# Will this change to a Trainium2 kernel pass its check?

The kernel runs 3 model parts in a row (pe, gru, lumina) on the 8 cores of one Trainium2 chip. It is written with Tile and Bass and kept as a source tree under src/, which a build step joins into one file. The check builds it, runs it in the instruction-level simulator with the race detector on, and compares the outputs with a reference. The source before the change passes.

## The change

~~~diff
--- a/src/gru/section.py
+++ b/src/gru/section.py
@@ -39,12 +39,13 @@
             recur.turn_state(nc, a, t, k, s, step, "on")
             down_e(nc, a, t, s, e, 2 if step + 1 < c.STEPS else 0)
         out.last(nc, a, t, s)
-        s.pb.wait(nc.sync, 6)
-        tk |= l_load.gate_up(nc, t, ins, stream)
-        tk["lw_o"] = []
+        tk |= {"lw_o": [], "lw_gu": []}
         for part in range(3):
             s.dn.wait(nc.sync, part + 1)
             tk["lw_o"] += l_load.w_o(nc, t, ins, stream, part)
+            if part < 2:
+                s.hm.wait(nc.sync, 2 * part + 3)
+                tk["lw_gu"].append(l_load.gate_up(nc, t, ins, stream, part))
         s.dn.wait(nc.sync, 4)
         tk |= l_load.rows(nc, t, every, stream)
         recur.store_rest(nc, a, t, s, 0)
--- a/src/lumina/load.py
+++ b/src/lumina/load.py
@@ -22,13 +22,10 @@
     return k
 def mlp_down(nc, t, ins, stream):
     return {"lw_down": [stream.load(nc.sync, t["lw_down"][:, :, :], ins["lumina_w_down"].rearrange("(c p) n -> p c n", p=128))]}
-def gate_up(nc, t, ins, stream):
-    k = {"lw_gu": []}
-    for m in range(2):
-        for name, src in (("lw_gate", "lumina_w_gate"), ("lw_up", "lumina_w_up")):
-            w = ins[src].rearrange("(c p) n -> p c n", p=128)
-            k["lw_gu"].append(stream.load(nc.sync, t[name][:, 6 * m : 6 * m + 6, :], w[:, 6 * m : 6 * m + 6, :]))
-    return k
+def gate_up(nc, t, ins, stream, i):
+    name, m = ("gate", "up")[i % 2], i // 2
+    w = ins["lumina_w_" + name].rearrange("(c p) n -> p c n", p=128)
+    return stream.load(nc.sync, t["lw_" + name][:, 6 * m : 6 * m + 6, :], w[:, 6 * m : 6 * m + 6, :])
 def w_o(nc, t, ins, stream, part):
     w = ins["lumina_w_o"].rearrange("(s d) n -> d s n", d=192)
     if part < 2:
--- a/src/lumina/sections.py
+++ b/src/lumina/sections.py
@@ -1,7 +1,7 @@
 from src.common.sems import Sems, close
 from src.common.warm import warm
 from src.lumina import attention, ln, load, mlp, proj, qkv
-def attend(tc, a, t, k, stream, tk):
+def attend(tc, a, t, k, ins, stream, tk):
     nc = tc.nc
     s = Sems(tc, "la", own="sd fin", pe="pj pv ms st2 po", act="q0 lr rs ex ln rc", dve="h2 on vs sq qg tt ro")
     done = {}
@@ -18,6 +18,8 @@
         for h in range(3):
             attention.weigh(nc, a, t, s, h)
         warm(nc, a, t, 18)
+        s.pj.wait(nc.sync, 1)
+        tk["lw_gu"] += [load.gate_up(nc, t, ins, stream, i) for i in (2, 3)]
         nc.scalar.preload_act_table_set("natural_log_exp_and_others")
         for j in range(3):
             qkv.add_bias(nc, a, t, s, j)
--- a/src/schedule.py
+++ b/src/schedule.py
@@ -54,7 +54,7 @@
     to_first(tc, pe_out.sends_e(t, y0[1]) + gru_out.sends(t, y1), [y0[1][:, :], y1[:, :]], "y1")
     flag = l_true_max.load_flag(nc, t)
     def before_heads():
-        sections.attend(tc, a, t, k, stream, tk)
+        sections.attend(tc, a, t, k, ins, stream, tk)
         l_true_max.again(tc, a, t, k, flag)
     exchange.scatter(tc, [(t["lrecv"][:, :, :, :], t["lsend"][:, :, :, :])], "R p S n i -> S p R n i", before_heads)
     sections.project(tc, a, t, k, stream, tk)
~~~

## Review

The change moves the lw_gate and lw_up loads out of one block behind pb 6 into two loads behind hm waits in src/gru/section.py and two behind pj in src/lumina/sections.py. What do lines 1 to 70 of src/gru/section.py show of semaphores, queues and order around these loads?

~~~text
$ cat -n src/gru/section.py | sed -n '1,70p'
1	from src.common.sems import Sems, close
2	from src.common.warm import warm
3	from src.gru import config as c
4	from src.gru import drive, load, out, recur
5	from src.lumina import fold, ln
6	from src.lumina import load as l_load
7	from src.pe import mlp
8	FREES = (5, 11, 17, 19)
9	def section(tc, a, t, k, ins, stream, tk, every):
10	    nc = tc.nc
11	    s = Sems(tc, "g", own="ho fin", pe="pb pt pr pz pn pe pl dn fm ht bt", act="r z n hl da", dve="dv h t1 t2 zh om on hm yp yl fy y st fi fo hr",
12	             pool="kp rs rv rp")
13	    done = {}
14	    a.used.clear()
15	    with tc.tile_critical(name="gru", done=done):
16	        tk["gxl"] = load.last_rows(nc, t, stream)
17	        e = iter(range(mlp.M))
18	        for b in range(3):
19	            drive.all_rows(nc, a, t, s, stream, tk, b)
20	        drive.first_state(nc, a, t, k, s, stream, tk)
21	        for b in range(3, 6):
22	            drive.all_rows(nc, a, t, s, stream, tk, b)
23	        down_e(nc, a, t, s, e, 5)
24	        for gate in (0, 2, 1):
25	            drive.share(nc, a, t, s, stream, tk, 0, gate)
26	        for step in range(c.STEPS):
27	            for gate in (0, 2, 1):
28	                recur.state_share(nc, a, t, s, stream, tk, step, gate)
29	            if step + 1 < c.STEPS:
30	                drive.share(nc, a, t, s, stream, tk, step + 1, 0)
31	                down_e(nc, a, t, s, e, 1)
32	                drive.share(nc, a, t, s, stream, tk, step + 1, 2)
33	                warm(nc, a, t, 1)
34	            else:
35	                out.early(nc, a, t, s, stream, tk)
36	            recur.turn_state(nc, a, t, k, s, step, "zh")
37	            if step + 1 < c.STEPS:
38	                drive.share(nc, a, t, s, stream, tk, step + 1, 1)
39	            recur.turn_state(nc, a, t, k, s, step, "on")
40	            down_e(nc, a, t, s, e, 2 if step + 1 < c.STEPS else 0)
41	        out.last(nc, a, t, s)
42	        s.pb.wait(nc.sync, 6)
43	        tk |= l_load.gate_up(nc, t, ins, stream)
44	        tk["lw_o"] = []
45	        for part in range(3):
46	            s.dn.wait(nc.sync, part + 1)
47	            tk["lw_o"] += l_load.w_o(nc, t, ins, stream, part)
48	        s.dn.wait(nc.sync, 4)
49	        tk |= l_load.rows(nc, t, every, stream)
50	        recur.store_rest(nc, a, t, s, 0)
51	        for b in (1, 3, 5):
52	            drive.store_all(nc, a, t, s, b)
53	        for step in range(c.STEPS):
54	            recur.gates(nc, a, t, s, step)
55	            recur.store_rest(nc, a, t, s, step + 1)
56	        for ticket in tk["gh0"]:
57	            stream.need(nc.vector, ticket)
58	        s.h.up(nc.vector.tensor_copy(t["gh"][:, :], t["gh0"][:, :]))
59	        recur.store_main(nc, a, t, s, 0)
60	        for b in (0, 2, 4):
61	            drive.store_all(nc, a, t, s, b)
62	        for step in range(c.STEPS):
63	            recur.products(nc, a, t, s, step)
64	            recur.store_main(nc, a, t, s, step + 1)
65	        out.add_last(nc, a, t, s)
66	        s.yl.wait(nc.vector, 1)
67	        ln.stats(nc, t, s, t["gyl"][:, :])
68	        out.add_early(nc, a, t, s)
69	        down_e(nc, a, t, s, e, 5)
70	        ln.mix(nc, a, t, k, s, 2)
~~~

These lines show that the old loads stood behind pb 6 on nc.sync at line 42, and that hm, pb, dn are semaphores of section g. The hazards in view are lw_gate and lw_up overlaying live GRU tiles, the counts hm 3, 5 and pj 1 being too weak, a wait cycle of sync against dn or hm, and ticket order in lw_gu. Which lines of src/ place, load, read or wait for lw_gate, lw_up and the ticket list lw_gu?

~~~text
$ grep -rnE 'lw_g|lw_up|lw_"|gate_up' src
src/gru/section.py:43:        tk |= l_load.gate_up(nc, t, ins, stream)
src/lumina/mlp.py:8:        for ticket in tk["lw_gu"]:
src/lumina/mlp.py:10:    for i, name in enumerate(("lw_gate", "lw_up")):
src/lumina/plan.py:32:    "lw_gate": ("B", 0, (128, 12, 512), BF),
src/lumina/plan.py:33:    "lw_up": ("B", 12288, (128, 12, 512), BF),
src/lumina/load.py:25:def gate_up(nc, t, ins, stream):
src/lumina/load.py:26:    k = {"lw_gu": []}
src/lumina/load.py:28:        for name, src in (("lw_gate", "lumina_w_gate"), ("lw_up", "lumina_w_up")):
src/lumina/load.py:30:            k["lw_gu"].append(stream.load(nc.sync, t[name][:, 6 * m : 6 * m + 6, :], w[:, 6 * m : 6 * m + 6, :]))
~~~

The printed head of src/gru/section.py names hm among the dve semaphores of section g. Which lines of src/ raise or wait on hm, dn, pb and pj, and on which engines?

~~~text
$ grep -rnE 's\.(hm|dn|pb|pj)\b' src
src/pe/proj.py:34:    s.pj.up(last)
src/pe/mlp.py:30:    s.dn.up(last)
src/pe/mlp.py:35:    s.dn.wait(nc.vector, i + 1)
src/pe/front.py:114:        s.pj.wait(nc.sync, 7)
src/pe/ln_m.py:21:    s.pj.wait(nc.vector, READY[own, n])
src/pe/back.py:47:        s.pj.wait(nc.sync, 3)
src/pe/qkv.py:53:        s.pj.up(last)
src/pe/qkv.py:57:    s.pj.wait(nc.scalar, count(turns, "pe", "KQ", m))
src/gru/drive.py:17:        s.hm.wait(pe, 1)
src/gru/drive.py:22:    s.pb.up(last)
src/gru/drive.py:28:        s.pb.wait(nc.scalar, b + 1)
src/gru/drive.py:31:        s.pb.wait(nc.vector, b + 1)
src/gru/recur.py:12:        s.hm.wait(pe, step + 1)
src/gru/recur.py:59:        s.hm.up(nc.vector.tensor_copy(t["ghT"][:, n, 0:4, :], cut(a.bank(3, 128))))
src/gru/recur.py:64:        s.hm.up(nc.vector.tensor_copy(t["glast"][:, 0:4, 16:32], cut(a.bank(3, 128))[:, :, 0:16]))
src/gru/recur.py:75:    s.hm.wait(nc.gpsimd, n + 1)
src/gru/section.py:42:        s.pb.wait(nc.sync, 6)
src/gru/section.py:46:            s.dn.wait(nc.sync, part + 1)
src/gru/section.py:48:        s.dn.wait(nc.sync, 4)
src/gru/section.py:82:        s.dn.up(mlp.spread_e(nc, a, t, stream, tk))
src/gru/section.py:86:        s.dn.wait(nc.vector, len(FREES) + 1)
src/gru/section.py:95:            s.dn.up(last)
src/gru/out.py:16:    s.hm.wait(nc.tensor, c.STEPS + 1)
src/lumina/proj.py:18:    s.pj.up(last)
src/lumina/proj.py:24:    s.pj.wait(v, 1)
src/lumina/qkv.py:13:    s.pj.up(last)
src/lumina/qkv.py:26:    s.pj.wait(nc.scalar, j + 1)
~~~

The B region holds lw_gate and lw_up by lines 32 and 33 of src/lumina/plan.py. Which other tiles of src/ does a plan place in B, and at what offsets?

~~~text
$ grep -rnE '\("B",|"B"' src
src/pe/front.py:31:            elif op == "B":
src/pe/front.py:53:            elif op == "B":
src/pe/plan.py:13:    "w_up0": ("B", 0, (128, 8, 2048), BF),
src/pe/plan.py:14:    "w_up1": ("B", 32768, (128, 8, 2048), BF),
src/gru/plan.py:3:    "w_in": ("B", 0, (128, 6, 2304), BF),
src/gru/plan.py:4:    "w_back": ("B", 27648, (128, 6, 2304), BF),
src/gru/plan.py:5:    "gw_o": ("B", 55296, (128, 6, 768), BF),
src/common/arena.py:6:REGIONS = {"A": (0, 65536), "B": (65536, 65536), "C": (131072, 16384), "D": (147456, 65344)}
src/lumina/plan.py:32:    "lw_gate": ("B", 0, (128, 12, 512), BF),
src/lumina/plan.py:33:    "lw_up": ("B", 12288, (128, 12, 512), BF),
src/lumina/plan.py:54:    "lln": ("B", 59392, (128, 768), F32),
src/lumina/plan.py:61:    "lmodh": ("B", 27648, (128, 384), F32),
src/lumina/plan.py:62:    "lh2": ("B", 29184, (128, 384), BF),
src/lumina/plan.py:63:    "lh2_own": ("B", 29952, (128, 12, 32), BF),
src/lumina/plan.py:64:    "lh2_all": ("B", 30720, (128, 8, 12, 32), BF),
src/lumina/plan.py:65:    "lsg": ("B", 36864, (128, 4, 256), F32),
src/lumina/plan.py:66:    "lhid": ("B", 40960, (128, 4, 256), BF),
src/lumina/plan.py:67:    "lps0": ("B", 43008, (128, 1536), BF),
src/lumina/plan.py:68:    "lps1": ("B", 46080, (128, 1536), BF),
src/lumina/plan.py:69:    "lpr": ("B", 49152, (128, 2, 1536), BF),
src/lumina/plan.py:70:    "lout": ("B", 55296, (128, 2, 1536), BF),
src/lumina/plan.py:71:    "ly": ("B", 64512, (128, 384), BF),
~~~

The grep shows recur.py raising hm at lines 59 and 64 and waiting at lines 12 and 75. What do all lines of src/gru/recur.py read and write around those increments, and on which engines?

~~~text
$ cat -n src/gru/recur.py | sed -n '1,80p'
1	from concourse import mybir
2	from src.gru import config as c
3	from src.gru.drive import N, R, Z, rows, turn
4	AF = mybir.ActivationFunctionType
5	ALU = mybir.AluOpType
6	def state_share(nc, a, t, s, stream, tk, step, gate):
7	    pe = nc.tensor
8	    if step == 0 and gate == 0:
9	        for ticket in tk["w_back"]:
10	            stream.need(pe, ticket)
11	    if gate == 0:
12	        s.hm.wait(pe, step + 1)
13	        s.hl.wait(pe, 2 * step + 2)
14	    at = c.D * gate
15	    for q in range(c.K):
16	        for g in range(c.FOLD):
17	            out = a.bank(gate, c.W, rows(g), at=c.W if gate == 2 else 0)
18	            last = pe.matmul(out, lhsT=t["ghT"][:, step, q, :], rhs=t["w_back"][:, q, at + c.W * g : at + c.W * g + c.W],
19	                             start=gate == 2 and q == 0, stop=q == c.K - 1, skip_group_check=True)
20	    (s.pr, s.pz, s.pn)[gate].up(last)
21	def gates(nc, a, t, s, step):
22	    s.pr.wait(nc.scalar, step + 1)
23	    s.t1.wait(nc.scalar, step)
24	    s.r.up(nc.scalar.activation(t["gr"][:, :], a.bank(R, c.W), AF.Sigmoid))
25	    s.pz.wait(nc.scalar, step + 1)
26	    s.om.wait(nc.scalar, step)
27	    s.z.up(nc.scalar.activation(t["gz"][:, :], a.bank(Z, c.W), AF.Sigmoid))
28	    s.t2.wait(nc.scalar, step + 1)
29	    s.on.wait(nc.scalar, step)
30	    s.n.up(nc.scalar.activation(t["gn"][:, :], t["gt"][:, :], AF.Tanh))
31	def products(nc, a, t, s, step):
32	    v = nc.vector
33	    s.r.wait(v, step + 1)
34	    s.pn.wait(v, step + 1)
35	    s.n.wait(v, step)
36	    s.t1.up(v.tensor_tensor(out=t["gt"][:, :], in0=a.bank(N, c.W, at=c.W), in1=t["gr"][:, :], op=ALU.mult))
37	    s.t1.wait(v, step + 1)
38	    s.t2.up(v.tensor_tensor(out=t["gt"][:, :], in0=a.bank(N, c.W), in1=t["gt"][:, :], op=ALU.add))
39	    s.z.wait(v, step + 1)
40	    s.h.wait(v, step + 1)
41	    s.pt.wait(v, step + 1)
42	    s.zh.up(v.tensor_tensor(out=t["gzh"][:, :], in0=t["gz"][:, :], in1=t["gh"][:, :], op=ALU.mult))
43	    s.om.up(v.tensor_scalar(t["gom"][:, :], t["gz"][:, :], -1.0, 1.0, ALU.mult, ALU.add))
44	    s.n.wait(v, step + 1)
45	    s.om.wait(v, step + 1)
46	    s.on.up(v.tensor_tensor(out=t["gon"][:, :], in0=t["gom"][:, :], in1=t["gn"][:, :], op=ALU.mult))
47	def turn_state(nc, a, t, k, s, step, which):
48	    if which == "zh":
49	        s.zh.wait(nc.tensor, step + 1)
50	        turn(nc, a, t["gzh"], k, True, False)
51	    else:
52	        s.on.wait(nc.tensor, step + 1)
53	        s.pt.up(turn(nc, a, t["gon"], k, False, True))
54	def cut(x):
55	    return x.rearrange("p (g i) -> p g i", g=c.FOLD)
56	def store_main(nc, a, t, s, n):
57	    s.pt.wait(nc.vector, n + 1)
58	    if n < c.STEPS:
59	        s.hm.up(nc.vector.tensor_copy(t["ghT"][:, n, 0:4, :], cut(a.bank(3, 128))))
60	        if n:
61	            s.on.wait(nc.vector, n)
62	            s.h.up(nc.vector.tensor_tensor(out=t["gh"][:, :], in0=t["gzh"][:, :], in1=t["gon"][:, :], op=ALU.add))
63	    else:
64	        s.hm.up(nc.vector.tensor_copy(t["glast"][:, 0:4, 16:32], cut(a.bank(3, 128))[:, :, 0:16]))
65	def store_rest(nc, a, t, s, n):
66	    s.pt.wait(nc.scalar, n + 1)
67	    for half in range(2):
68	        p = slice(64 * half, 64 * half + 64)
69	        src = cut(a.bank(4, 128, rows=p))[:, half::2, :]
70	        if n < c.STEPS:
71	            s.hl.up(nc.scalar.copy(t["ghT"][p, n, 4:6, :], src))
72	        else:
73	            s.hl.up(nc.scalar.copy(t["glast"][p, 4:6, 16:32], src[:, :, 0:16]))
74	def keep(nc, t, s, n):
75	    s.hm.wait(nc.gpsimd, n + 1)
76	    s.hl.wait(nc.gpsimd, 2 * n + 2)
77	    src = t["ghT"][:, n, :, 0:16]
78	    out = t["gtr"][:, :, 16 * n - 16 : 16 * n] if n < 5 else t["glast"][:, :, 0:16]
79	    s.kp.up(nc.gpsimd.tensor_copy(out, src))
~~~

The grep shows drive.py raising pb at line 22 and waiting on hm 1 at line 17. What do all lines of src/gru/drive.py read in the tiles of the GRU weights and rows, and in what order?

~~~text
$ cat -n src/gru/drive.py | sed -n '1,80p'
1	from src.gru import config as c
2	R, Z, N = 0, 1, 2
3	BLOCK, BANKS = 384, (0, 1, 2, 5, 7, 3)
4	def rows(g):
5	    return slice(32 * g, 32 * g + 32)
6	def selectors(nc, t, k, s):
7	    s.se.up(nc.vector.memset(t["gsel"][:, :, :], 0.0))
8	    s.se.wait(nc.vector, 1)
9	    nc.vector.memset(t["gsel"][96:97, :, :], 1.0)
10	    s.se.up(nc.vector.tensor_copy(t["gsel"][0:96, :, 0:16], k.ident[0:96, 0:96].rearrange("p (t i) -> p t i", t=c.STEPS)))
11	def all_rows(nc, a, t, s, stream, tk, b):
12	    pe = nc.tensor
13	    if b == 0:
14	        for ticket in tk["w_in"]:
15	            stream.need(pe, ticket)
16	    if b == 5:
17	        s.hm.wait(pe, 1)
18	    at = BLOCK * b
19	    out = a.bank(BANKS[b], BLOCK, rows=slice(0, 96))
20	    for q in range(c.K):
21	        last = pe.matmul(out, lhsT=t["gxT"][:, q, :], rhs=t["w_in"][:, q, at : at + BLOCK], start=q == 0, stop=q == c.K - 1)
22	    s.pb.up(last)
23	def driven(t, at, w):
24	    return t["gdrz"][:, at : at + w] if at < 1536 else t["gdn"][:, at - 1536 : at - 1536 + w]
25	def store_all(nc, a, t, s, b):
26	    src, out = a.bank(BANKS[b], BLOCK, rows=slice(0, 96)), driven(t, BLOCK * b, BLOCK)[0:96]
27	    if b % 2:
28	        s.pb.wait(nc.scalar, b + 1)
29	        s.da.up(nc.scalar.copy(out, src))
30	    else:
31	        s.pb.wait(nc.vector, b + 1)
32	        s.dv.up(nc.vector.tensor_copy(out, src))
33	def share(nc, a, t, s, stream, tk, step, gate):
34	    pe = nc.tensor
35	    for ticket in tk["gb"]:
36	        stream.need(pe, ticket)
37	    (s.r, s.z, s.t2)[gate].wait(pe, step)
38	    s.dv.wait(pe, gate + 1)
39	    s.da.wait(pe, gate + 1)
40	    for g in range(c.FOLD):
41	        pe.matmul(a.bank(gate, c.W, rows(g)), lhsT=t["gsel"][:, step, :], rhs=driven(t, c.D * gate + c.W * g, c.W), start=True, stop=gate == 2, skip_group_check=True)
42	def first_state(nc, a, t, k, s, stream, tk):
43	    for ticket in tk["gh0"]:
44	        stream.need(nc.tensor, ticket)
45	    s.h.wait(nc.tensor, 1)
46	    s.pt.up(turn(nc, a, t["gh0"], k, True, True))
47	def turn(nc, a, part, k, start, stop):
48	    nc.tensor.matmul(a.bank(3, 128), lhsT=part[:, 0:128], rhs=k.ident, start=start, stop=stop, skip_group_check=True)
49	    for half in range(2):
50	        last = nc.tensor.matmul(a.bank(4, 128, rows=slice(64 * half, 64 * half + 64)), lhsT=part[:, 128:192], rhs=k.ident, start=start, stop=stop, skip_group_check=True)
51	    return last
~~~

The plans show w_in at offset 0 with 6*2304*2 = 27648 bytes, so it covers both lw_gate and lw_up. Drive.py line 21 reads it ahead of pb, while hm increments in recur.py wait on pt. The imports name src/common/sems.py for Sems and close. What do up, wait and close do, and how does close handle sync?

~~~text
$ cat -n src/common/sems.py | sed -n '1,80p'
1	ENGINES = {"pe": "tensor", "act": "scalar", "dve": "vector", "pool": "gpsimd"}
2	class Sem:
3	    def __init__(self, tc, name):
4	        self.sem = tc.alloc_semaphore(name)
5	        self.n = self.base = 0
6	        self.seen = {}
7	    def rebase(self):
8	        self.base = self.n
9	        return self
10	    def count(self):
11	        return self.n - self.base
12	    def up(self, inst, by=1):
13	        inst.then_inc(self.sem, by)
14	        self.n += by
15	        return self.count()
16	    def wait(self, engine, value):
17	        key = str(engine.engine)
18	        value += self.base
19	        if value > self.base and value > self.seen.get(key, 0):
20	            engine.wait_ge(self.sem, value)
21	            self.seen[key] = value
22	class Sems:
23	    banks = {}
24	    @classmethod
25	    def start(cls):
26	        cls.banks.clear()
27	    def __init__(self, tc, section, own="", **by_engine):
28	        for name in own.split():
29	            setattr(self, name, Sem(tc, f"{section}_{name}"))
30	        for engine, names in by_engine.items():
31	            bank = self.banks.setdefault(engine, [])
32	            for i, name in enumerate(names.split()):
33	                if i == len(bank):
34	                    bank.append(Sem(tc, f"{engine}_{i}"))
35	                assert not hasattr(self, name), name
36	                setattr(self, name, bank[i].rebase())
37	def close(nc, a, s, done, engines, early=(), dram=(), most=None, late=()):
38	    named = [n for _, names in early for n in names]
39	    for sem, names in early:
40	        done[(sem.sem, sem.n)] = a.whole(*names)
41	    if most:
42	        done[(most.sem, most.n)] = a.touched(*named, *late)
43	    for e in engines.split():
44	        s.fin.up(getattr(nc, ENGINES[e]).drain(fusable=True))
45	    done[(s.fin.sem, s.fin.n)] = (a.whole(*late) if most else a.touched(*named)) + list(dram)
~~~

The diff adds sync's wait on pj 1 and two loads to attend in src/lumina/sections.py. What does the whole of that function do before and after this place, and what does its close wait for?

~~~text
$ cat -n src/lumina/sections.py | sed -n '1,80p'
1	from src.common.sems import Sems, close
2	from src.common.warm import warm
3	from src.lumina import attention, ln, load, mlp, proj, qkv
4	def attend(tc, a, t, k, stream, tk):
5	    nc = tc.nc
6	    s = Sems(tc, "la", own="sd fin", pe="pj pv ms st2 po", act="q0 lr rs ex ln rc", dve="h2 on vs sq qg tt ro")
7	    done = {}
8	    a.used.clear()
9	    with tc.tile_critical(name="lumina_attention", done=done):
10	        for j in range(3):
11	            qkv.project(nc, a, t, s, j)
12	        for u in range(2):
13	            qkv.values(nc, a, t, s, u)
14	        qkv.means_and_turns(nc, a, t, k, s, (0, 1))
15	        qkv.means_and_turns(nc, a, t, k, s, (2,))
16	        for h in range(3):
17	            attention.scores(nc, a, t, s, h)
18	        for h in range(3):
19	            attention.weigh(nc, a, t, s, h)
20	        warm(nc, a, t, 18)
21	        nc.scalar.preload_act_table_set("natural_log_exp_and_others")
22	        for j in range(3):
23	            qkv.add_bias(nc, a, t, s, j)
24	        qkv.root(nc, a, t, k, s, (0, 1))
25	        qkv.root(nc, a, t, k, s, (2,))
26	        for i in range(2):
27	            attention.exponentials(nc, a, t, s, i)
28	        attention.invert(nc, a, t, s)
29	        s.on.up(nc.vector.memset(t["lV"][:, :, :], 1.0))
30	        nc.vector.memset(t["lsend"][0:64, :, 1, :], 0.0)
31	        s.on.wait(nc.vector, 1)
32	        qkv.spread(nc, t, s)
33	        for j in range(3):
34	            qkv.scale_square(nc, t, s, j)
35	        for u in range(2):
36	            qkv.store_values(nc, a, t, s, u)
37	        qkv.turn(nc, a, t, s, (0, 1))
38	        qkv.turn(nc, a, t, s, (2,))
39	        attention.divide(nc, a, t, s)
40	        close(nc, a, s, done, "dve act pe", [(s.sd, ["lsend"])])
41	def project(tc, a, t, k, stream, tk):
42	    nc = tc.nc
43	    s = Sems(tc, "lo", own="ho fin", pe="pj fm ht", dve="rb m4 xt xm st fi fo hs hr", pool="rv rp")
44	    done = {}
45	    a.used.clear()
46	    with tc.tile_critical(name="lumina_projection", done=done):
47	        proj.pair_up(nc, t, s)
48	        proj.project(nc, a, t, s, stream, tk)
49	        proj.add(nc, a, t, s, stream, tk)
50	        ln.stats(nc, t, s, t["lxm"][:, :])
51	        ln.mix(nc, a, t, k, s, 2)
52	        ln.unmix(nc, a, t, s, 2)
53	        ln.rstd(nc, t, k, s)
54	        ln.normalize_second(nc, t, s)
55	        ln.transpose(nc, a, t, k, s, t["lh2"], 4, 3)
56	        ln.store(nc, a, t, s, t["lh2_own"][:, :, :], 4, 3)
57	        warm(nc, a, t, 20)
58	        close(nc, a, s, done, "dve pe pool", [(s.ho, ["lh2_own"])])
59	def feed_forward(tc, a, t, k, ins, stream, tk):
60	    nc = tc.nc
61	    s = Sems(tc, "lm", own="s0 s1 fin", pe="pg pd", act="sg", dve="hd")
62	    done = {}
63	    a.used.clear()
64	    with tc.tile_critical(name="lumina_mlp", done=done):
65	        for m in range(4):
66	            mlp.hidden(nc, a, t, s, stream, tk, m)
67	            if m == 0:
68	                s.pg.wait(nc.sync, 1)
69	                tk |= load.mlp_down(nc, t, ins, stream)
70	            mlp.silu(nc, a, t, s, m)
71	            mlp.multiply(nc, a, t, s, m)
72	        for i in range(3):
73	            mlp.down(nc, a, t, s, stream, tk, i, range(3))
74	        for i in range(3):
75	            mlp.down(nc, a, t, s, stream, tk, i, (3,))
76	        for i in range(3, 6):
77	            mlp.down(nc, a, t, s, stream, tk, i)
78	        for i in range(6):
79	            mlp.store(nc, a, t, s, i)
80	        warm(nc, a, t, 10)
~~~

The grep shows line 8 of src/lumina/mlp.py consuming lw_gu tickets and line 10 using lw_gate and lw_up. Which engine takes the tickets, in which order, and which halves are read after which ticket?

~~~text
$ cat -n src/lumina/mlp.py | sed -n '1,60p'
1	from concourse import mybir
2	from src.lumina import config as c
3	AF = mybir.ActivationFunctionType
4	ALU = mybir.AluOpType
5	DOWN = tuple((u, n) for u in range(2) for n in range(3))
6	def hidden(nc, a, t, s, stream, tk, m):
7	    if m == 0:
8	        for ticket in tk["lw_gu"]:
9	            stream.need(nc.tensor, ticket)
10	    for i, name in enumerate(("lw_gate", "lw_up")):
11	        out = a.bank(2 * m + i, 256).rearrange("p (s i) -> p s i", s=8)
12	        for ch in range(c.K):
13	            last = nc.tensor.matmul(out, lhsT=t[name][:, ch, 128 * m : 128 * m + 128], rhs=t["lh2_all"][:, :, ch, :], start=ch == 0, stop=ch == c.K - 1)
14	        s.pg.up(last)
15	def silu(nc, a, t, s, m):
16	    s.pg.wait(nc.scalar, 2 * m + 1)
17	    s.sg.up(nc.scalar.activation(t["lsg"][:, m, :], a.bank(2 * m, 256), AF.Silu))
18	def multiply(nc, a, t, s, m):
19	    s.sg.wait(nc.vector, m + 1)
20	    s.pg.wait(nc.vector, 2 * m + 2)
21	    cut = lambda x: x.rearrange("p (s n i) -> p s n i", s=8, n=2)
22	    out = t["lhid"][:, m, :].rearrange("p (n s i) -> p s n i", n=2, s=8)
23	    s.hd.up(nc.vector.tensor_tensor(out=out, in0=cut(a.bank(2 * m + 1, 256)), in1=cut(t["lsg"][:, m, :]), op=ALU.mult))
24	def down(nc, a, t, s, stream, tk, i, ms=range(4)):
25	    u, n = DOWN[i]
26	    for ticket in tk["lw_down"]:
27	        stream.need(nc.tensor, ticket)
28	    for m in ms:
29	        s.hd.wait(nc.tensor, m + 1)
30	        last = nc.tensor.matmul(a.bank(3 * u + n), lhsT=t["lhid"][:, m, 128 * u : 128 * u + 128], rhs=t["lw_down"][:, m, 512 * n : 512 * n + 512], start=m == 0, stop=m == 3)
31	    if m == 3:
32	        s.pd.up(last)
33	def store(nc, a, t, s, i):
34	    u, n = DOWN[i]
35	    eng = nc.vector if i % 2 else nc.scalar
36	    s.pd.wait(eng, i + 1)
37	    out = t[f"lps{u}"][:, 512 * n : 512 * n + 512]
38	    (s.s0, s.s1)[u].up(nc.vector.tensor_copy(out, a.bank(3 * u + n)) if i % 2 else nc.scalar.copy(out, a.bank(3 * u + n)))
39	def reduce(nc, a, t, k, s):
40	    for u, pick in enumerate((k.pick0, k.pick1)):
41	        for g in range(4):
42	            last = nc.tensor.matmul(a.bank(0, c.W, rows=slice(32 * g, 32 * g + 32)), lhsT=pick[:, 0:32], rhs=t["lpr"][:, u, c.W * g : c.W * g + c.W], start=u == 0, stop=u == 1, skip_group_check=True)
43	    s.pr.up(last)
44	def finish(nc, a, t, s):
45	    v = nc.vector
46	    s.pr.wait(v, 1)
47	    s.yt.up(v.tensor_tensor(out=t["lt32"][:, :], in0=a.bank(0, c.W), in1=t["mod5"][:, :], op=ALU.mult))
48	    s.yt.wait(v, 1)
49	    s.y.up(v.tensor_tensor(out=t["ly"][:, :], in0=t["lxm"][:, :], in1=t["lt32"][:, :], op=ALU.add))
~~~

Sems.py banks each engine's semaphores by position with a base, attend closes on dve act pe, and mlp.py line 8 makes nc.tensor take all lw_gu tickets at m == 0. Section closes call a.whole and a.touched, and attend now touches lw_gate and lw_up. What does src/common/arena.py do with used, touched and whole, and how are the overlaid tiles placed?

~~~text
$ cat -n src/common/arena.py | sed -n '1,55p'
1	from concourse import mybir
2	BF = mybir.dt.bfloat16
3	F32 = mybir.dt.float32
4	I32 = mybir.dt.int32
5	SIZE = {BF: 2, F32: 4, I32: 4}
6	REGIONS = {"A": (0, 65536), "B": (65536, 65536), "C": (131072, 16384), "D": (147456, 65344)}
7	TOTAL = 212800
8	BANK = 512
9	class Tensors(dict):
10	    def __init__(self, used):
11	        super().__init__()
12	        self.used = used
13	    def __getitem__(self, name):
14	        self.used.add(name)
15	        return super().__getitem__(name)
16	    def read(self, name):
17	        return super().__getitem__(name)
18	class Arena:
19	    def __init__(self, nc):
20	        self.nc = nc
21	        base = -(-nc.sbuf_base // 32) * 32
22	        self.slab = nc.alloc_sbuf_tensor("arena_slab", [128, TOTAL], mybir.dt.uint8)
23	        self.base = base
24	        self.pairs = [nc.alloc_psum_tensor(f"banks{2 * i}{2 * i + 1}", [128, 2 * BANK], F32) for i in range(4)]
25	        self.used = set()
26	        self.t = Tensors(self.used)
27	    def place(self, plan):
28	        for name, (region, offset, shape, dtype) in plan.items():
29	            start, room = REGIONS[region]
30	            size = SIZE[dtype]
31	            for n in shape[1:]:
32	                size *= n
33	            assert offset % 32 == 0 and offset + size <= room, (name, offset, size, room)
34	            assert name not in self.t, name
35	            self.t[name] = self.nc.alloc_sbuf_tensor_at(name, list(shape), dtype, offset=self.base + start + offset)
36	        return self.t
37	    def bank(self, i, cols=BANK, rows=slice(0, 128), at=0):
38	        start = BANK * (i % 2) + at
39	        assert start + cols <= 2 * BANK
40	        self.used.add(i // 2)
41	        return self.pairs[i // 2][rows, start : start + cols]
42	    def bank_bf(self, i, cols=2 * BANK, rows=slice(0, 128), at=0):
43	        return self.bank(i, cols // 2, rows, at // 2).bitcast(BF)
44	    def whole(self, *names):
45	        out = []
46	        for n in names:
47	            x = self.pairs[n] if isinstance(n, int) else dict.__getitem__(self.t, n)
48	            out.append(x[tuple(slice(None) for _ in x.shape)])
49	        return out
50	    def touched(self, *but):
51	        names = [n for n in self.used if n not in but]
52	        return self.whole(*sorted(names, key=str))
~~~

The grep shows pj raised in src/lumina/qkv.py at line 13 and awaited at line 26. What do the lines of qkv.py that raise pj read, and what must be done ahead of them on nc.tensor?

~~~text
$ cat -n src/lumina/qkv.py | sed -n '1,68p'
1	from concourse import mybir
2	from src.lumina import config as c
3	AF = mybir.ActivationFunctionType
4	ALU = mybir.AluOpType
5	TILES = (((0, 128, 0),), ((192, 128, 0),), ((128, 64, 0), (320, 64, 64)))
6	def spread(nc, t, s):
7	    s.h2.up(nc.vector.tensor_copy(t["hn2"][:, :, :].rearrange("p q (s i) -> p s q i", s=8), t["hn_all"][:, :, :, :]))
8	def project(nc, a, t, s, j):
9	    for at, m, p in TILES[j]:
10	        out = a.bank(j, 256, rows=slice(p, p + m)).rearrange("p (s i) -> p s i", s=8)
11	        for q in range(c.K1):
12	            last = nc.tensor.matmul(out, lhsT=t["lwqkv"][:, q, at : at + m], rhs=t["hn_all"][:, :, q, :], start=q == 0, stop=q == c.K1 - 1)
13	    s.pj.up(last)
14	def values(nc, a, t, s, u):
15	    s.h2.wait(nc.tensor, 1)
16	    ps = a.bank(3 + u, 192)
17	    for q in range(c.K1):
18	        nc.tensor.matmul(ps, lhsT=t["hn2"][:, q, 128 * u : 128 * u + 128], rhs=t["lwqkv"][:, q, 384:576], start=q == 0, stop=False)
19	    s.pv.up(nc.tensor.matmul(ps, lhsT=t["ones"][0:1, :], rhs=t["lbv"][:, :], start=False, stop=True))
20	def store_values(nc, a, t, s, u):
21	    s.pv.wait(nc.vector, u + 1)
22	    s.on.wait(nc.vector, 1)
23	    out = t["lV"][:, u, :].rearrange("p (x d) -> p x d", x=5)[:, 0::2, :]
24	    s.vs.up(nc.vector.tensor_copy(out, a.bank(3 + u, 192).rearrange("p (h d) -> p h d", h=3)))
25	def add_bias(nc, a, t, s, j):
26	    s.pj.wait(nc.scalar, j + 1)
27	    s.q0.up(nc.scalar.activation(t["lq0"][:, j, :], a.bank(j, 256), AF.Identity, bias=t["lbias"][:, j : j + 1]))
28	def scale_square(nc, t, s, j):
29	    s.q0.wait(nc.vector, j + 1)
30	    q = t["lq0"][:, j, :]
31	    s.sq.up(nc.vector.tensor_tensor(out=t["lsq"][:, j, :], in0=q, in1=q, op=ALU.mult))
32	    s.qg.up(nc.vector.tensor_scalar(t["lqg"][:, j, :], q, t["lgv"][:, j : j + 1], None, ALU.mult))
33	def means_and_turns(nc, a, t, k, s, js):
34	    n = len(js)
35	    s.sq.wait(nc.tensor, js[-1] + 1)
36	    s.qg.wait(nc.tensor, js[-1] + 1)
37	    cols = lambda x: t[x][:, js[0] : js[-1] + 1, :].rearrange("p j q -> p (j q)")
38	    nc.tensor.matmul(a.bank(5 if n == 2 else 6, 256 * n), lhsT=k.head_mean, rhs=cols("lsq"), start=True, stop=True, skip_group_check=True)
39	    rot = a.bank(7, 512) if n == 2 else a.bank(6, 256, at=256)
40	    s.ms.up(nc.tensor.matmul(rot, lhsT=k.rot, rhs=cols("lqg"), start=True, stop=True, skip_group_check=True))
41	def root(nc, a, t, k, s, js):
42	    n, i = len(js), 1 if len(js) == 2 else 2
43	    s.ms.wait(nc.scalar, i)
44	    out = t["lrs"][:, js[0] : js[-1] + 1, :].rearrange("p j q -> p (j q)")
45	    tmp = t["lln"][:, 256 * js[0] : 256 * (js[-1] + 1)]
46	    s.lr.up(nc.scalar.activation(tmp, a.bank(5 if n == 2 else 6, 256 * n), AF.Ln, bias=k.eps6[:, 0:1]))
47	    s.lr.wait(nc.scalar, s.lr.count())
48	    s.rs.up(nc.scalar.activation(out, tmp, AF.Exp, scale=-0.5))
49	def turn(nc, a, t, s, js):
50	    v, n, i = nc.vector, len(js), 1 if len(js) == 2 else 2
51	    js = slice(js[0], js[-1] + 1)
52	    rot = (a.bank(7, 512) if n == 2 else a.bank(6, 256, at=256)).rearrange("p (j q) -> p j q", j=n)
53	    sin, cos = (t[x][:, :].unsqueeze(1).broadcast_to([128, n, 256]) for x in ("sinL", "cosL"))
54	    s.ms.wait(v, i)
55	    if n == 1:
56	        s.lr.wait(v, 2)
57	    s.tt.up(v.tensor_tensor(out=t["ltmp"][:, js, :], in0=rot, in1=sin, op=ALU.mult))
58	    out = t["lrope"][:, js, :]
59	    s.tt.up(v.tensor_tensor(out=out, in0=t["lqg"][:, js, :], in1=cos, op=ALU.mult))
60	    s.tt.wait(v, s.tt.count())
61	    s.tt.up(v.tensor_tensor(out=out, in0=out, in1=t["ltmp"][:, js, :], op=ALU.add))
62	    s.rs.wait(v, i)
63	    s.tt.wait(v, s.tt.count())
64	    if n == 2:
65	        s.ro.up(v.tensor_tensor(out=out, in0=out, in1=t["lrs"][:, js, :], op=ALU.mult))
66	    else:
67	        for dst, p in ((t["lrope"][0:64, 2, :], slice(0, 64)), (t["lk2"][:, :], slice(64, 128))):
68	            s.ro.up(v.tensor_tensor(out=dst, in0=t["lrope"][p, 2, :], in1=t["lrs"][p, 2, :], op=ALU.mult))
~~~

The w_in tickets still need checking for a cycle with hm. Where are the tickets awaited on the way to hm 3 and hm 5 loaded: before line 42 of src/gru/section.py or after?

~~~text
$ grep -rnE 'load\.(weights|first|small|w_in|w_down|w_mod|projections|gains|modulation|last_rows|mlp_down|down|w_o|rows)\(|load import|import load|tk\[.w_down|tk\["(row|w_back|gb|gh0)' src
src/pe/proj.py:12:    for ticket in (tk["row"]["b_o"], tk["ls_a"]):
src/pe/mlp.py:28:        stream.need(nc.tensor, tk["w_down"][m // 4])
src/pe/mlp.py:53:    for ticket in (tk["row"]["ls_m"], tk["row"]["b_down"]):
src/pe/front.py:4:from src.lumina import load as l_load
src/pe/front.py:99:        tk.update(load.first(nc, t, ins, stream))
src/pe/front.py:106:        tk.update(l_load.modulation(nc, t, ins, stream))
src/pe/front.py:115:        tk["w_mod"].append(l_load.w_mod(nc, t, ins, stream, 2))
src/pe/front.py:117:        tk["w_down"] = load.down(nc, t, ins, stream, 1)
src/pe/ln_a.py:7:    stream.need(nc.vector, tk["gb"][0])
src/pe/ln_a.py:11:    for ticket in [tk["gb"][1]] + tk["w"] + tk["b"]:
src/pe/mlp_section.py:3:from src.gru import load as gru_load
src/pe/mlp_section.py:5:from src.lumina import load as l_load
src/pe/mlp_section.py:14:        tk |= gru_load.first(nc, t, ins, stream)
src/pe/mlp_section.py:17:        tk |= l_load.projections(nc, t, ins, stream)
src/pe/mlp_section.py:19:        tk |= gru_load.w_in(nc, t, ins, stream)
src/pe/mlp_section.py:21:        tk |= gru_load.weights(nc, t, ins, stream)
src/pe/mlp_section.py:22:        tk |= gru_load.small(nc, t, ins, stream)
src/pe/back.py:3:from src.lumina import load as l_load
src/pe/back.py:46:        tk["w_down"] = load.down(nc, t, ins, stream, 0) + tk["w_down"]
src/pe/back.py:48:        tk |= l_load.gains(nc, t, ins, stream)
src/pe/load.py:28:    for ticket in tk["w"] + tk["cs"] + tk["gb"] + tk["b"]:
src/gru/drive.py:35:    for ticket in tk["gb"]:
src/gru/drive.py:43:    for ticket in tk["gh0"]:
src/gru/recur.py:9:        for ticket in tk["w_back"]:
src/gru/section.py:6:from src.lumina import load as l_load
src/gru/section.py:16:        tk["gxl"] = load.last_rows(nc, t, stream)
src/gru/section.py:47:            tk["lw_o"] += l_load.w_o(nc, t, ins, stream, part)
src/gru/section.py:49:        tk |= l_load.rows(nc, t, every, stream)
src/gru/section.py:56:        for ticket in tk["gh0"]:
src/gru/out.py:26:    for ticket in tk["gb_o"] + tk["gb_ol"] + tk["gxl"]:
src/lumina/sections.py:69:                tk |= load.mlp_down(nc, t, ins, stream)
~~~

The last grep shows the GRU loads first, w_in, weights and small called in src/pe/mlp_section.py lines 14 to 22, and w_down loaded in front.py and back.py. None of these stands behind sync's new waits, so no cycle through sync is in view. Tile's entry waits for attend were not seen. Does the check agree that the kernel passes?

## Verdict

1. The change splits the four lw_gate/lw_up loads: the first halves wait on hm 3 and hm 5 in the gru section, the second halves on pj 1 in attend. Before, pb 6 guarded all four.
2. Overwrite: w_in (B, 0 to 6*2304*2 = 27648) holds all bytes of both tiles. Its reader is drive.py line 21 on nc.tensor. The sixth block precedes both turns of step 0 in section.py, and hm 3 follows pt 3 (recur.py lines 57 to 59), raised by tensor in step 1. The pb wait is therefore implied. Attend's loads follow those waits on sync; no other lumina tile in B starts below 27648 (plan.py).
3. Counts: hm rises once per store_main, on vector. pj rises three times on tensor. Sem adds a base, and no line of sems.py resets a semaphore; Sems.start clears only the table of banks.
4. Blocking: tickets ahead of hm 5 are loaded in mlp_section.py lines 14 to 22, back.py or front.py, before sync's new waits. dn 1 to 4 come from down_e on tensor. pj 1 needs no later sync load.
5. Readers: mlp.py line 8 takes all four tickets on tensor before the first matmul; index, name and half give gate 0, up 0, gate 1, up 1, as before.
6. Weighing most: attend's done lists lw_gate and lw_up although fin does not cover their DMA. The tickets order the later reader, and no later tile lies on those bytes. Tile's lowering of sync's entry in attend is unseen, likely harmless. It passes.

Forecast: passes.

## The check

~~~text
tile_stack_pe_gru_lumina.py: 50 modules, 2214 lines
Relative error of output 0 in the simulator: 3.136e-03
Relative error of output 1 in the simulator: 4.564e-03
Relative error of output 2 in the simulator: 5.014e-03
1 passed
~~~

## What the pass rests on

The check agrees: 1 passed. The hm waits are not the single guard: dn 1 also follows the sixth w_in block on nc.tensor. The tickets of attend's two late loads remain as the order between those DMAs and the matmuls of mlp.hidden. Does the race detector report a race once these two tickets are dropped?

The tickets of the second halves of lw_gate and lw_up, added to lw_gu in attend, make nc.tensor wait at line 9 of src/lumina/mlp.py before the matmuls read chunks 6 to 11. The fin count of attend rises on vector, scalar and tensor drains and covers no DMA of sync. Without the two tickets the loads still start, but the DMA writes and the matmul reads have no order, so the race detector should report a data race on lw_gate or lw_up.

~~~diff
--- a/src/lumina/sections.py
+++ b/src/lumina/sections.py
@@ -19,7 +19,7 @@
             attention.weigh(nc, a, t, s, h)
         warm(nc, a, t, 18)
         s.pj.wait(nc.sync, 1)
-        tk["lw_gu"] += [load.gate_up(nc, t, ins, stream, i) for i in (2, 3)]
+        late = [load.gate_up(nc, t, ins, stream, i) for i in (2, 3)]
         nc.scalar.preload_act_table_set("natural_log_exp_and_others")
         for j in range(3):
             qkv.add_bias(nc, a, t, s, j)
~~~

The build should succeed, and the simulator should stop with a RaceCondition between a DMA write of nc.sync to lw_gate (or lw_up) and a matmul of nc.tensor in mlp.hidden that reads it.

~~~text
tile_stack_pe_gru_lumina.py: 50 modules, 2214 lines
E   concourse.bass_interp.WorkerRaceCondition: Worker process crashed during simulation: 1 (exit code 1), 2 (exit code 1), 3 (exit code 1), 4 (exit code 1), 5 (exit code 1), 6 (exit code 1), 7 (exit code 1), 8 (exit code 1)
E   Worker 1 raised bass_rust.RaceCondition: Single-core race (core 0)
E   READ(timed_kernel/lw_gate_219) without proper synchronization with prior op WRITE(timed_kernel/lw_gate_219) that updates load_SP_6 to 144, but this READ only waited on load_SP_6 >= 128. The prior op is SDMA packets on HWDGE queue of SP (qSPDynamicHW) engines 0,1,2,3,4,5,6,7,8,9,10,11,12,13,14,15 (#102 on engine 0).
E   Prior Instruction I-4994 :  SP DMACopy wait:S[g_ho]>=1 out=[dt.bfloat16@timed_kernel/lw_gate_219_set+3072:[[6144, 128], [512, 6], [1, 512]]] in=[dt.bfloat16@lumina_w_gate_set+393216:[[512, 128], [65536, 6], [1, 512]]] queue=qSPDynamicHW mode=Copy oob_is_err=True cce_op=AluOpType.bypass single_packet=False ant_dge_precooked=True  update:S[load_SP_6]+=16 layer=timed_kernel
E   Current Instruction I-5273 :  PE Matmult out=[dt.float32@banks01_set:[[1024, 128], [1, 256]]] in=[dt.bfloat16@timed_kernel/lh2_all_251_set+192:[[3072, 128], [384, 8], [1, 32]], dt.bfloat16@timed_kernel/lw_gate_219_set+3072:[[6144, 128], [1, 128]]] start_tensor_calc=False stop_tensor_calc=False tile_size=(128, 128) tile_position=(0, 0)  layer=timed_kernel
E   Prior WRITE AP: PhysicalAccessPattern(ap=[[6144, 128], [512, 6], [1, 512]], offset=3072, dtype=dt.bfloat16, dynamic_ap_info=None, memref='timed_kernel/lw_gate_219', memsetref='timed_kernel/lw_gate_219_set', shape_register=None, bass_ap=None)
E   Current READ AP: PhysicalAccessPattern(ap=[[6144, 128], [1, 128]], offset=3072, dtype=dt.bfloat16, dynamic_ap_info=None, memref='timed_kernel/lw_gate_219', memsetref='timed_kernel/lw_gate_219_set', shape_register=None, bass_ap=None)
E   Shadow view of prior WRITE:2141
E   Shadow view of current READ:1037
E   Prior Instruction Traceback:
E     File "test_sim_stack_pe_gru_lumina.py", line 1161, in test_tile_stack_pe_gru_lumina
E       _rtest()
E     File "test_sim_stack_pe_gru_lumina.py", line 867, in test_tile_stack_pe_gru_lumina
E       _ret = tile_stack_pe_gru_lumina_kernel(tc, ins, outs)
E     File "src/main.py:8, in tile_stack_pe_gru_lumina_kernel
E       schedule__run(tc, ins, outs)
E     File "src/schedule.py:59, in schedule__run
E       common_exchange__scatter(tc, [(t["lrecv"][:, :, :, :], t["lsend"][:, :, :, :])], "R p S n i -> S p R n i", before_heads)
E     File "src/common/exchange.py:6, in common_exchange__scatter
E       made = body()
E     File "src/schedule.py:57, in before_heads
E       lumina_sections__attend(tc, a, t, k, ins, stream, tk)
E     File "src/lumina/sections.py:22, in lumina_sections__attend
E       late = [lumina_load__gate_up(nc, t, ins, stream, i) for i in (2, 3)]
E     File "src/lumina/load.py:28, in lumina_load__gate_up
E       return stream.load(nc.sync, t["lw_" + name][:, 6 * m : 6 * m + 6, :], w[:, 6 * m : 6 * m + 6, :])
E     File "src/common/stream.py:15, in load
E       queue.dma_start(out=out, in_=in_).then_inc(sem, 16)
E   Current Instruction Traceback:
E     File "test_sim_stack_pe_gru_lumina.py", line 1161, in test_tile_stack_pe_gru_lumina
E       _rtest()
E     File "test_sim_stack_pe_gru_lumina.py", line 867, in test_tile_stack_pe_gru_lumina
E       _ret = tile_stack_pe_gru_lumina_kernel(tc, ins, outs)
E     File "src/main.py:8, in tile_stack_pe_gru_lumina_kernel
E       schedule__run(tc, ins, outs)
E     File "src/schedule.py:64, in schedule__run
E       lumina_sections__feed_forward(tc, a, t, k, ins, stream, tk)
E     File "src/lumina/sections.py:68, in lumina_sections__feed_forward
E       lumina_mlp__hidden(nc, a, t, s, stream, tk, m)
E     File "src/lumina/mlp.py:13, in lumina_mlp__hidden
E       last = nc.tensor.matmul(out, lhsT=t[name][:, ch, 128 * m : 128 * m + 128], rhs=t["lh2_all"][:, :, ch, :], start=ch == 0, stop=ch == lumina_config__K - 1)
E   caused by RuntimeError: in instruction I-5273: OpDebugInfo(OpDebugInfoData { op_name: None, tensorizer_id: None, filename: Some("tile_stack_pe_gru_lumina.py"), lineno: Some(1093), bass_funcname: Some("lumina_mlp__hidden"), kernel_name: Some("test_tile_stack_pe_gru_lumina:timed_kernel"), 
E   (The other workers' errors are in this exception's `raised`, and on stderr.)
1 failed
~~~

## Why

The changed kernel passes. Two orders bear on it. First, w_in shares bytes of B with lw_gate and lw_up; its sixth block in src/gru/drive.py precedes on nc.tensor the matmuls behind dn 1 and, through pt, hm 3. No run isolates the hm, dn or pj waits; the printed DMA of attend also waits for g_ho. Second, src/lumina/mlp.py makes nc.tensor wait for the tickets in lw_gu before its first matmul, and attend adds those of its two late loads. With these two dropped, worker 1 raised RaceCondition: the matmul read lw_gate having waited for load_SP_6 >= 128, while the DMA of nc.sync raises it to 144. In these runs the kernel held with the tickets of all four lw_gate and lw_up loads in lw_gu, and failed where two loads started without theirs.

Read before the verdict: src/gru/section.py:1-70, src/gru/recur.py:1-80, src/gru/drive.py:1-80, src/common/sems.py:1-80, src/lumina/sections.py:1-80, src/lumina/mlp.py:1-60, src/common/arena.py:1-55, src/lumina/qkv.py:1-68.
